# Will this change to a Trainium2 kernel pass its check?

The kernel runs 3 model parts in a row (tinystar, lstm, stablelm) on the 8 cores of one Trainium2 chip. It is written with Tile and Bass and kept as a source tree under src/, which a build step joins into one file. The check builds it, runs it in the instruction-level simulator with the race detector on, and compares the outputs with a reference. The source before the change passes.

## The change

~~~diff
--- a/src/late.py
+++ b/src/late.py
@@ -1,7 +1,7 @@
 from src.stablelm.layer import Attention
 from src.tinystar import handover
 LATE = """
-    d0 r0 x1 d1 k4  r1 x2 p0 d2 k2  s r2 d3 k2 b1 k2 b1  r3 b3 b1 o d4 b1  b1 r4 p2 b1  b1 p3 b1 b1 d5 r5 d6 p4
+    d0 r0 x1 d1 k3  r1 x2 p0 d2 k3  s r2 d3 k2 b1 k2 b1  r3 b3 b1 o d4 b1 k5 b1 r4 p2 b1  b1 p3 b1 b1 d5 r5 d6 p4
     b1 m6 y b2 p5  d7 r7 p6 v c b1 p7
 """
 def late_layers(core, lstm, keys, angles, y0, outs):
--- a/src/loads.py
+++ b/src/loads.py
@@ -12,13 +12,12 @@
     kv1, q1, o1, up1, down1 = tinystar.loads(ins, 1)
     return [
         kv0, q0,
-        Gate("kv0"), o0, *up0, *down0[:2], kv1, *down0[2:], keys[0], q1, keys[1], o1, keys[2],
-        Gate("kv1+"), up1[0], keys[3], *up1[1:], *down1[:3], *keys[4:6], down1[3], w_in, w_back, keys[6],
-        Gate("xt"), lstm_o, *keys[7:10],
-        Gate("state0"), *keys[10:12],
-        Gate("x1"), *keys[12:14],
-        Gate("state1"), *keys[14:],
-        Gate("rows"), sq, sk, sv, *values[0:2],
+        Gate("kv0"), o0, *up0, *down0[:2], kv1, *down0[2:], q1, o1,
+        Gate("kv1+"), *up1, *down1[:3], down1[3], w_in, w_back, *keys[:2],
+        Gate("xt"), lstm_o, *keys[2:6],
+        Gate("x1"), *keys[6:10],
+        Gate("x2"), *keys[10:12],
+        Gate("rows"), *keys[12:], sq, sk, sv, *values[0:2],
         Gate("state3"), so, *values[2:],
     ]
 
--- a/src/schedule.py
+++ b/src/schedule.py
@@ -41,15 +41,12 @@
                 first.append(lstm_weights.turn_gate_biases(core, "up"))
             elif norm == "a1":
                 core.stable_gains.turn("total")
-                keys.turn_groups(2, "SS")
-            elif norm == "m1":
-                keys.turn_groups(2, "SS")
         x, lstm_input = tinystar.run(core, x, load_rest, idle)
         y0 = handover.round_output(core, x)
         lstm_input.send_first(y0)
         keys.role = "late"
         core.nc.scalar.preload_act_table(ACT.Exp)
-        keys.turn_groups(2)
-        core.warm(5, "rows")
+        keys.turn_groups(1)
+        core.warm(8, "rows")
         late_layers(core, Lstm(core, *first, late[1], lstm_input), keys, late[2], y0, outs)
 
~~~

## Review

The diff moves key loads later, changes the late order's k tokens and removes turn_groups calls from the tinystar layers. This read is to find out how src/loads.py queues the loads.

~~~text
$ cat -n src/loads.py | sed -n '1,80p'
1	from src.common.stream import Gate
2	from src.lstm import weights as lstm
3	from src.stablelm import cache
4	from src.stablelm import weights as stablelm
5	from src.tinystar import weights as tinystar
6	def bulk(core, ins):
7	    keys = [cache.key_load(ins, g) for g in range(16)]
8	    values = [cache.value_load(ins, g) for g in range(16)]
9	    w_in, w_back, lstm_o = lstm.loads(ins, core.pid)
10	    sq, sk, sv, so = stablelm.loads(ins)
11	    kv0, q0, o0, up0, down0 = tinystar.loads(ins, 0)
12	    kv1, q1, o1, up1, down1 = tinystar.loads(ins, 1)
13	    return [
14	        kv0, q0,
15	        Gate("kv0"), o0, *up0, *down0[:2], kv1, *down0[2:], keys[0], q1, keys[1], o1, keys[2],
16	        Gate("kv1+"), up1[0], keys[3], *up1[1:], *down1[:3], *keys[4:6], down1[3], w_in, w_back, keys[6],
17	        Gate("xt"), lstm_o, *keys[7:10],
18	        Gate("state0"), *keys[10:12],
19	        Gate("x1"), *keys[12:14],
20	        Gate("state1"), *keys[14:],
21	        Gate("rows"), sq, sk, sv, *values[0:2],
22	        Gate("state3"), so, *values[2:],
23	    ]
~~~

The diff shows the whole late order string, but only the first line of its reader. This read is to find out how src/late.py parses the tokens k3, k2 and k5 and which calls each one makes.

~~~text
$ cat -n src/late.py | sed -n '1,80p'
1	from src.stablelm.layer import Attention
2	from src.tinystar import handover
3	LATE = """
4	    d0 r0 x1 d1 k4  r1 x2 p0 d2 k2  s r2 d3 k2 b1 k2 b1  r3 b3 b1 o d4 b1  b1 r4 p2 b1  b1 p3 b1 b1 d5 r5 d6 p4
5	    b1 m6 y b2 p5  d7 r7 p6 v c b1 p7
6	"""
7	def late_layers(core, lstm, keys, angles, y0, outs):
8	    attention = kept = last = None
9	    for piece in LATE.split():
10	        kind, _, value = piece[0], None, piece[1:]
11	        if kind == "d":
12	            lstm.drive(int(value))
13	        elif kind == "r":
14	            lstm.step(int(value))
15	        elif kind == "x":
16	            lstm.receive(int(value))
17	        elif kind == "m":
18	            everywhere, firsts = attention.open_outs()
19	            firsts = [lstm.open_rows(2, 5), lstm.open_rows(5, 8), *firsts]
20	            attention.exchange = last = lstm.step_with_last_exchange(int(value), everywhere, firsts)
21	        elif kind == "p":
22	            lstm.project(int(value))
23	        elif kind == "s":
24	            lstm.share()
25	            attention = Attention(core, keys, angles, lstm.early)
26	        elif kind == "k":
27	            keys.turn_groups(int(value), "SS" if attention else "VS")
28	        elif kind == "b":
29	            attention.emit(int(value))
30	        elif kind == "w":
31	            core.warm(int(value), "odd")
32	        elif kind == "o":
33	            kept = handover.send_output(core, y0)
34	        elif kind == "c":
35	            lstm.store_early(outs[1])
36	            handover.store_output(core, kept, outs[0])
37	        elif kind == "y":
38	            last.send_to_first({0: lstm.rows[:, 2:5, :]})
39	        elif kind == "v":
40	            lstm.store(outs[1])
41	    last.send_to_first({1: lstm.rows[:, 5:8, :], 2: attention.mine[:]})
42	    attention.store(outs[2])
43	    lstm.store(outs[1])
~~~

src/loads.py takes the key loads from src.stablelm's cache; the counts of the turn_groups calls and of the k tokens sum to 2+2+2+4+2+2+2=16 before and 1+3+3+2+2+5=16 after. This read is to find out where keys are stored and what a turn waits on.

~~~text
$ cat -n src/stablelm/cache.py | sed -n '1,80p'
1	from src.common.stream import Load
2	from src.common.types import BF16, P
3	from src.stablelm.config import GROUP_SEQS
4	from src.stablelm.plan import values_spot
5	def group(cache, g):
6	    view = cache[:, :, :, :].rearrange("b h (sh sl) e -> (h sh) b (sl e)", sl=4)
7	    return view[:, g * GROUP_SEQS : (g + 1) * GROUP_SEQS, :]
8	def flat(tile):
9	    return tile[:].rearrange("p b a n -> p b (a n)")
10	def key_load(ins, g):
11	    return Load(f"keys{g}", [P, GROUP_SEQS, 2, P], [(flat, group(ins["stablelm_k_past"], g))], "keys", 4096 * g)
12	def value_load(ins, g):
13	    return Load(f"values{g}", [P, GROUP_SEQS, 2, P], [(flat, group(ins["stablelm_v_past"], g))], *values_spot(g))
14	class Keys:
15	    def __init__(self, core, role):
16	        self.core, self.tiles, self.role = core, [], role
17	    def turn(self, engines="VS"):
18	        core, nc, g = self.core, self.core.nc, len(self.tiles)
19	        tile = core.stream.get(f"keys{g}", ahead=1)
20	        self.tiles.append(tile)
21	        for half in range(2):
22	            bank = core.arena.bank(self.role, [P, 4, 2, P], BF16, turn=half, name=f"keys_bank{g}{half}")
23	            for b in range(4):
24	                for a in range(2):
25	                    nc.tensor.transpose(bank[:, b, a, :], tile[:, 4 * half + b, a, :], core.consts.eye[:])
26	            copy = nc.vector.tensor_copy if engines[half] == "V" else nc.scalar.copy
27	            copy(tile[:, 4 * half : 4 * half + 4, :, :], bank[:])
28	    def turn_groups(self, n, engines="VS"):
29	        for _ in range(n):
30	            self.turn(engines)
~~~

src/loads.py imports Gate from src.common.stream. This read is to find out how the stream emits, which engine or queue issues the loads, how tiles are placed, and when a mark is set.

~~~text
$ cat -n src/common/stream.py | sed -n '1,80p'
1	from src.common.order import wait_for
2	from src.common.ring import SLOT, SLOTS
3	from src.common.types import BF16
4	SEMAPHORES = 12
5	IN_FLIGHT = 4
6	RUN = 4608
7	class Load:
8	    def __init__(self, name, shape, parts, spot=None, at=0, run=RUN):
9	        self.name, self.shape, self.parts, self.spot, self.at, self.run = name, shape, parts, spot, at, run
10	class Gate:
11	    def __init__(self, name):
12	        self.name = name
13	class Stream:
14	    def __init__(self, core, items):
15	        self.core, self.items, self.next, self.slot, self.count = core, list(items), 0, 0, 0
16	        self.landed = [core.tc.alloc_semaphore(f"landed{i}") for i in range(SEMAPHORES)]
17	        self.tiles, self.marks, self.gate, self.sections = {}, {}, None, []
18	    def open(self, name, marks):
19	        self.marks[name], self.marks[name + "+"] = marks
20	    def start(self, name):
21	        while name not in self.tiles:
22	            self._step()
23	    def run_ahead(self, count):
24	        for _ in range(count):
25	            if self.next == len(self.items) or (isinstance(self.items[self.next], Gate) and self.items[self.next].name not in self.marks):
26	                return
27	            self._step()
28	    def get(self, name, ahead=4):
29	        self.start(name)
30	        self.run_ahead(ahead)
31	        return self.tiles[name]
32	    def _step(self):
33	        item, core = self.items[self.next], self.core
34	        self.next += 1
35	        if isinstance(item, Gate):
36	            self.gate = self.marks[item.name]
37	            return
38	        if item.spot is None:
39	            spot, at = "ring", self.slot % SLOTS * SLOT
40	            self.slot += 1
41	        else:
42	            spot, at = item.spot, item.at
43	        tile = core.arena.tile(spot, item.shape, BF16, at=at, name=f"w_{item.name}")
44	        landed = self.landed[self.count % SEMAPHORES]
45	        self.count += 1
46	        done = {(landed, 16 * len(item.parts)): [tile[:]]}
47	        with core.tc.tile_critical(name=f"load_{item.name}", done=done) as section:
48	            for pick, source in item.parts:
49	                core.nc.sync.dma_start(out=pick(tile), in_=source, max_dma_last_dim=item.run).then_inc(landed, 16)
50	        if self.gate is not None:
51	            wait_for(core.tc, section, self.gate.ins.name, "bulk loads wait for the exchange")
52	        self.sections.append(section)
53	        if len(self.sections) > IN_FLIGHT:
54	            wait_for(core.tc, section, self.sections[-1 - IN_FLIGHT].name, "an exchange queues behind loads in flight")
55	        self.tiles[item.name] = tile
56	def whole(tile):
57	    return tile[:]
~~~

The gate names that the diff leaves are kv0, kv1+, xt, x1, x2, rows and state3. This search is to find out where src/ sets each mark and calls the stream.

~~~text
$ grep -rnE 'stream\.|\.mark\(|"x1"|"x2"|f"x\{|f"state\{|"rows"|"kv1\+"|"xt"' src
src/tinystar/handover.py:15:            self.tiles.append(core.arena.tile("xt", [P, 8, KT, n], BF16, at=at, name=f"xt{first}"))
src/tinystar/handover.py:32:                self.core.stream.open("xt", self.send(0, self.exchange))
src/tinystar/output.py:6:    w, nc = core.stream.get(f"o{i}"), core.nc
src/tinystar/layer.py:43:            core.stream.start("up01")
src/tinystar/project.py:21:    w = core.stream.get(f"kv{i}")
src/tinystar/project.py:29:    core.stream.open(f"kv{i}", exchange.send(mine[:], "R (j m) f -> S (R m) j f", sizes={"m": 16}))
src/tinystar/project.py:32:    w = core.stream.get(f"q{i}")
src/tinystar/plan.py:13:    ("rows", 9728),
src/tinystar/ffn.py:37:    ups = [core.stream.get(f"up{i}{j}", ahead=0) for j in range(HIDDEN // WIDTH)]
src/tinystar/ffn.py:38:    downs = [core.stream.get(f"down{i}{j}", ahead=0) for j in range(HIDDEN // WIDTH)]
src/tinystar/ffn.py:51:    core.stream.run_ahead(4)
src/schedule.py:22:        core.stream.start("q0")
src/schedule.py:27:        core.rows = Rows(core, "rows", tinystar_weights.row_vectors(ins), core.nc.scalar)
src/schedule.py:53:        core.warm(5, "rows")
src/lstm/step.py:41:            self.tile = core.arena.tile("state", [P, KT, SEQS], BF16, at=1536 * ((t + 1) % 2), name=f"state{t + 1}")
src/lstm/step.py:46:        self.core.stream.open(f"state{self.t}", self.exchange.send(mine[:], "R p f -> S p R f", part=self.part))
src/lstm/output.py:18:    bank = core.arena.bank("rows", [SEQS, P], F32, name=f"y1_{t}_bank")
src/lstm/output.py:25:    exchange = Exchange(core, [rows[:].rearrange("s r t u -> s r (t u)")], stream="rows")
src/lstm/output.py:28:    core.stream.open("rows", exchange.send(flat, "R (c j) f -> S (j c) R f", sizes={"c": 8}))
src/lstm/layer.py:12:        self.w_in, self.w_back, self.w_o = stream.get("w_in"), stream.get("w_back"), stream.get("lstm_o")
src/lstm/layer.py:23:        last = self.core.arena.tile("xt", [P, KT, SEQS], BF16, name="last_state")
src/lstm/layer.py:37:        self.core.stream.open(f"x{part}", self.input.send(part))
src/lstm/plan.py:3:    ("xt", 9216),
src/lstm/plan.py:10:BANKS = {"gates": (0, 1, 3), "rows": (3, 1, 1)}
src/loads.py:16:        Gate("kv1+"), up1[0], keys[3], *up1[1:], *down1[:3], *keys[4:6], down1[3], w_in, w_back, keys[6],
src/loads.py:17:        Gate("xt"), lstm_o, *keys[7:10],
src/loads.py:19:        Gate("x1"), *keys[12:14],
src/loads.py:21:        Gate("rows"), sq, sk, sv, *values[0:2],
src/stablelm/mix.py:20:    values = {g: core.stream.get(f"values{g}", ahead=0) for g in groups}
src/stablelm/output.py:14:    w, bank = core.stream.get("so"), core.arena.bank("late", [P, MINE], F32, name="y2_bank")
src/stablelm/project.py:33:    w = core.stream.get(f"s{name}", ahead=1)
src/stablelm/cache.py:19:        tile = core.stream.get(f"keys{g}", ahead=1)
src/stablelm/scores.py:36:        core.stream.start(f"values{GROUPS // 2 + GROUPS // 4 * half - 1}")
src/stablelm/scores.py:39:    core.stream.start("so")
~~~

stream.get at src/common/stream.py line 28 steps through gates, and line 36 needs an opened mark. Attention is imported from src.stablelm.layer, and late.py calls emit on it. This read is to find out which pieces emit advances and where keys are first read.

~~~text
$ cat -n src/stablelm/layer.py | sed -n '1,59p'
1	from src.common.types import BF16, F32, P
2	from src.stablelm import mix as mixing
3	from src.stablelm import project, softmax
4	from src.stablelm.config import HEAD, HEADS, MINE
5	from src.stablelm.scores import scores
6	from src.stablelm.output import mix_everywhere, output, rows_on_first, store_output
7	from src.stablelm.weights import cast_angles
8	class Attention:
9	    def __init__(self, core, keys, angles, rows):
10	        self.core, self.rows, self.every, self.exchange, self.mine = core, None, None, None, None
11	        self.pieces = task(self, core, keys, angles, rows)
12	    def emit(self, n=1):
13	        for _ in range(n):
14	            next(self.pieces)
15	    def open_outs(self):
16	        self.every, out = mix_everywhere(self.core)
17	        self.rows, slots = rows_on_first(self.core)
18	        return [out], [slots]
19	    def store(self, out):
20	        store_output(self.core, self.rows, out)
21	def task(layer, core, keys, angles, rows):
22	    arena, nc = core.arena, core.nc
23	    angles = cast_angles(core, angles)
24	    queries = project.cleared_queries(core)
25	    x = project.take_rows(core, rows)
26	    xn = project.normed(core, x)
27	    yield
28	    h = project.turned(core, xn)
29	    yield
30	    qk = arena.tile("qk", [P, 2, HEADS, HEAD], BF16, name="qk")
31	    bank = arena.bank("qk", [P, 2, MINE], F32, name="sqk_bank")
32	    for i, name in enumerate(("q", "k")):
33	        project.project(core, h, name, bank[:, i, :])
34	        yield
35	        project.rotated(core, bank[:, i, :], angles, qk[:, i, :, :], name)
36	    value = arena.bank("odd", [P, MINE], F32, name="sv_bank")
37	    project.project(core, h, "v", value[:])
38	    yield
39	    project.turned_queries(core, qk[:, 0, :, :], queries)
40	    yield
41	    v_new = arena.tile("v_new", [P, MINE], BF16, name="v_new")
42	    nc.vector.tensor_copy(v_new[:], value[:])
43	    new = project.new_scores(core, qk)
44	    yield
45	    s = yield from scores(core, keys, queries)
46	    weights, sums = softmax.cleared_weights(core)
47	    top = softmax.tops(core, s)
48	    yield
49	    negative, wide = softmax.maxima(core, top, new)
50	    yield
51	    spread = softmax.spread_maxima(core, wide)
52	    softmax.cache_weights(core, s, spread, weights, sums)
53	    diagonal = softmax.new_weights(core, new, negative)
54	    yield
55	    mix = yield from mixing.mixed(core, weights, sums, diagonal, v_new)
56	    layer.exchange.send(mix[:].rearrange("p i b -> p (i b)"), "R p f -> S p R f", part=1)
57	    yield
58	    layer.mine = output(core, x, layer.every)
59	    yield
~~~

The earlier list shows scores.py calling stream.start at lines 36 and 39. This read is to find out which key tiles the scores read and when, against the new k5.

~~~text
$ cat -n src/stablelm/scores.py | sed -n '1,40p'
1	from src.common.pipe import pipe
2	from src.common.types import F32, P
3	from src.stablelm.config import GROUP_SEQS, GROUPS, HEADS, SEQS
4	CHUNK, HALF = 32, 64
5	def quadrant(ap, h):
6	    return ap[32 * h : 32 * (h + 1)]
7	def score_half(core, keys, queries, out, half):
8	    arena, nc = core.arena, core.nc
9	    firsts = [HALF * half + CHUNK * n for n in range(HALF // CHUNK)]
10	    banks = [arena.bank("late", [P, CHUNK, 2, 2, HEADS], F32, turn=n, name=f"scores{b}") for n, b in enumerate(firsts)]
11	    with pipe(core, f"scores{half}") as body:
12	        for first, bank in zip(firsts, banks):
13	            for b in range(first, first + CHUNK):
14	                for a in range(2):
15	                    moving = queries[:, :, :, :, b].rearrange("p s i j -> p (s i j)")
16	                    stationary = keys.tiles[b // GROUP_SEQS][:, b % GROUP_SEQS, a, :]
17	                    target = bank[:, b - first, a, :, :].rearrange("p s h -> p (s h)")
18	                    last = nc.tensor.matmul(target, stationary, moving, start=True, stop=True)
19	            scored = body.step("tensor", last)
20	            body.finished("tensor", *keys.tiles[first // GROUP_SEQS : (first + CHUNK) // GROUP_SEQS])
21	            for engine in ("vector", "scalar"):
22	                body.wait(engine, "tensor", scored)
23	            for h in range(HEADS):
24	                source = quadrant(bank[:], h)[:, :, :, :, h].rearrange("p b a s -> p b (a s)")
25	                target = quadrant(out[:, first : first + CHUNK, :], h)
26	                if h % 2:
27	                    body.step("scalar", nc.scalar.copy(target, source))
28	                else:
29	                    body.step("vector", nc.vector.tensor_copy(target, source))
30	        body.finished("tensor", queries)
31	        body.finished("vector", out, *banks)
32	        body.finished("scalar", out, *banks)
33	def scores(core, keys, queries):
34	    out = core.arena.tile("scores", [P, SEQS, 4], F32, name="scores")
35	    for half in range(SEQS // HALF):
36	        core.stream.start(f"values{GROUPS // 2 + GROUPS // 4 * half - 1}")
37	        score_half(core, keys, queries, out, half)
38	        yield
39	    core.stream.start("so")
40	    return out
~~~

layer.py yields number scores half 0 as piece 8, and the b tokens up to the one after k5 sum 1+1+3+1+1+1=8, so k5 stands right before it. Key tiles are placed at 4096*g in the keys spot by src/stablelm/cache.py line 11. This read is to find out where src/stablelm/plan.py puts the values and which spots overlap.

~~~text
$ cat -n src/stablelm/plan.py | sed -n '1,38p'
1	FIXED = [("stable_gains_rows", 2048)]
2	WORK = [
3	    ("y0", 1536),
4	    ("values", 8192),
5	    ("sx", 2048),
6	    ("query_blocks", 2048),
7	    ("v_new", 512),
8	    ("scores", 2048),
9	    ("top", 256),
10	    ("spread_max", 512),
11	]
12	SHARED = {"weight_sums": "smix_all", "y2_mine": "v_new", "smix": "spread_max"}
13	WEIGHTS = {"sk": 0, "sv": 8192, "so": 55296, "sq": 63488}
14	GAP, GAP_BYTES = 16384, 20480
15	EARLY = [
16	    ("sxn", 2048),
17	    ("sh", 4096),
18	    ("qk", 1024),
19	    ("turning", 1024),
20	    ("product", 1024),
21	    ("angles_cast", 64),
22	]
23	LATE = [
24	    ("shifted", 2048),
25	    ("weight_blocks", 4096),
26	    ("new_diagonal", 1024),
27	    ("srec", 2048),
28	    ("smix_half", 2048),
29	    ("smix_all", 4096),
30	    ("y2", 4096),
31	]
32	BANKS = {"late": (5, 1, 2), "qk": (7, 1, 1), "odd": (4, 1, 1)}
33	def values_spot(group):
34	    if group < 2:
35	        return "values", 4096 * group
36	    if group < 4:
37	        return "ring", WEIGHTS["sq"] + 4096 * (group - 2)
38	    return ("ring", 4096 * (group - 4)) if group < 8 else ("keys", 4096 * (group - 8))
~~~

run_ahead in stream.py goes past a gate only when its mark is set, and a load without a spot takes the next ring slot. This search is to find out which spots sit in keys, late or ring.

~~~text
$ grep -rnE '"keys"|"ring"|"late"|BANKS =|SLOTS? =|SHARED =|turn_keys|stream=|collective\(|pipe_semaphores|Load\(' src
src/tinystar/layer.py:38:        core.warm(3, "turn_keys")
src/tinystar/plan.py:16:SHARED = {"const_raw": "hid", "kv": "mixed", "x_first": "mix", "gains_rows": "x", "y0t": "hid"}
src/tinystar/plan.py:17:BANKS = {
src/tinystar/plan.py:20:    "turn_keys": (2, 1, 2),
src/tinystar/weights.py:9:    kv = Load(f"kv{i}", [P, KT, 2 * HEAD], [
src/tinystar/weights.py:13:    q = Load(f"q{i}", [P, KT, WIDTH], [(whole, spread(w["q"]))])
src/tinystar/weights.py:14:    o = Load(f"o{i}", [P, KT, WIDTH], [(whole, w["o"].rearrange("(k p) n -> p k n", p=P))])
src/tinystar/weights.py:18:        ups.append(Load(f"up{i}{j}", [P, KT, WIDTH], [(whole, spread(w["up"][:, cut]))]))
src/tinystar/weights.py:19:        downs.append(Load(f"down{i}{j}", [P, KT, WIDTH], [(whole, spread(w["down"][cut, :]))]))
src/tinystar/ffn.py:8:BANKS = 4
src/schedule.py:37:        keys = Keys(core, "turn_keys")
src/schedule.py:50:        keys.role = "late"
src/common/transpose.py:11:    core.warm(3, "turn_keys")
src/common/pipe.py:7:        instruction.then_inc(self.core.pipe_semaphores[engine], 1)
src/common/pipe.py:12:            getattr(self.core.nc, engine).wait_ge(self.core.pipe_semaphores[other], value)
src/common/pipe.py:21:            done[core.pipe_semaphores[engine], value] = tiles
src/common/core.py:10:        self.pipe_semaphores = {e: tc.alloc_semaphore(f"pipe_{e}") for e in ENGINES}
src/common/stream.py:39:            spot, at = "ring", self.slot % SLOTS * SLOT
src/common/plan.py:8:BANKS = tinystar.BANKS | lstm.BANKS | stablelm.BANKS
src/common/plan.py:27:KEYS = lay(RING, [("ring", SLOT * SLOTS)])
src/common/plan.py:28:WORK = lay(KEYS, [("keys", 65536)])
src/common/ring.py:1:SLOT = 9216
src/common/ring.py:2:SLOTS = 8
src/common/exchange.py:18:    def __init__(self, core, outs=(), firsts=(), stream=None):
src/common/exchange.py:24:        self.manager = core.tc.collective(replica_groups=GROUP, shared_outs=shared, sems=2 * self.left, stream=stream, **ties)
src/lstm/output.py:25:    exchange = Exchange(core, [rows[:].rearrange("s r t u -> s r (t u)")], stream="rows")
src/lstm/plan.py:10:BANKS = {"gates": (0, 1, 3), "rows": (3, 1, 1)}
src/lstm/weights.py:12:        Load("w_in", [P, KT, 4, P], gate_blocks(ins["lstm_w_in"], pid), "ring", WEIGHTS["w_in"]),
src/lstm/weights.py:13:        Load("w_back", [P, KT, 4, P], gate_blocks(ins["lstm_w_back"], pid), "ring", WEIGHTS["w_back"]),
src/lstm/weights.py:14:        Load("lstm_o", [P, KT, P], [(whole, ins["lstm_w_o"][:, :].rearrange("(k p) n -> p k n", p=P))], "ring", WEIGHTS["lstm_o"]),
src/stablelm/mix.py:21:    bank = core.arena.bank("late", [P, HALF, 2, HEADS], F32, turn=half, name=f"smix{half}")
src/stablelm/output.py:14:    w, bank = core.stream.get("so"), core.arena.bank("late", [P, MINE], F32, name="y2_bank")
src/stablelm/project.py:19:    banks = [arena.bank("late", [P, BLOCKS // 2, SEQS], BF16, turn=j, name=f"sh_bank{j}") for j in range(2)]
src/stablelm/plan.py:12:SHARED = {"weight_sums": "smix_all", "y2_mine": "v_new", "smix": "spread_max"}
src/stablelm/plan.py:32:BANKS = {"late": (5, 1, 2), "qk": (7, 1, 1), "odd": (4, 1, 1)}
src/stablelm/plan.py:37:        return "ring", WEIGHTS["sq"] + 4096 * (group - 2)
src/stablelm/plan.py:38:    return ("ring", 4096 * (group - 4)) if group < 8 else ("keys", 4096 * (group - 8))
src/stablelm/weights.py:8:    out = [Load(f"s{k}", [P, KT, MINE], halves(k), "ring", WEIGHTS[f"s{k}"]) for k in ("q", "k", "v")]
src/stablelm/weights.py:10:    return out + [Load("so", [P, KT, MINE], [(whole, o)], "ring", WEIGHTS["so"])]
src/stablelm/cache.py:11:    return Load(f"keys{g}", [P, GROUP_SEQS, 2, P], [(flat, group(ins["stablelm_k_past"], g))], "keys", 4096 * g)
(43 lines in all)
~~~

Without key loads between, run_ahead reaches ring tiles sooner. This read is to find out the get order in src/tinystar/layer.py.

~~~text
$ cat -n src/tinystar/layer.py | sed -n '1,54p'
1	from concourse import bass
2	from src.common.types import BF16, F32, P
3	from src.common.exchange import Exchange
4	from src.tinystar.attend import Attention
5	from src.tinystar.config import HEAD, HEADS, LAYERS, TOKENS, WIDTH
6	from src.tinystar.handover import Input
7	from src.tinystar.project import keys_and_values, normed, queries
8	from src.tinystar.ffn import feed_forward
9	from src.tinystar.output import attention_output
10	def load_tokens(core, ins):
11	    raw = core.arena.tile("x_first", [P, WIDTH], BF16, name="x_first")
12	    rows = ins["tinystar_x"].rearrange("(m c) d -> c m d", c=8)
13	    core.nc.sync.dma_start(out=raw[:], in_=rows[bass.ds(core.pid, 1), :, :].squeeze(0))
14	    return raw
15	def padded(core):
16	    arena, nc = core.arena, core.nc
17	    qt = arena.tile("qt", [P, TOKENS * HEADS], BF16, name="qt")
18	    kt = [arena.tile("kt", [P, 8, P], BF16, at=2048 * v, name=f"kt{v}") for v in range(2)]
19	    core.vo = arena.tile("vo", [P, 8, P], BF16, name="vo")
20	    nc.gpsimd.memset(qt[HEAD:P, :], 0.0)
21	    for v in range(2):
22	        nc.gpsimd.memset(kt[v][HEAD:P, :, :], 0.0)
23	    nc.gpsimd.memset(kt[1][HEAD : HEAD + 3, :, :], 1.0)
24	    nc.gpsimd.memset(core.vo[:, :, HEAD : HEAD + 1], 1.0)
25	    return qt, kt
26	def run(core, x, load_rest, idle):
27	    raw, x = x, core.arena.tile("x", [P, WIDTH], F32, name="x")
28	    core.warm(26, "wide")
29	    for i in range(LAYERS):
30	        every = core.arena.tile("kv_all", [P, 8, 2 * HEAD], BF16, name=f"kv_all{i}")
31	        exchange = Exchange(core, [every[:]])
32	        before = None if i else lambda: core.gains.turn("total")
33	        h = normed(core, x if i else raw, i, "g_a", "b_a", f"a{i}", before)
34	        if i == 0:
35	            core.nc.scalar.copy(x[:], raw[:])
36	            qt, kt = padded(core)
37	        keys_and_values(core, i, h, every, exchange)
38	        core.warm(3, "turn_keys")
39	        queries(core, i, h, qt)
40	        attention = Attention(core, i, qt, kt)
41	        if i == 0:
42	            core.consts.cast("step", "spread", "split")
43	            core.stream.start("up01")
44	            load_rest()
45	        attention.take(every)
46	        mix = attention.run()
47	        attention_output(core, i, x, mix)
48	        if i == LAYERS - 1:
49	            lstm_input = Input(core)
50	        idle(f"m{i}")
51	        h = normed(core, x, i, "g_m", "b_m", f"m{i}")
52	        feed_forward(core, i, x, h)
53	        idle(f"a{i + 1}")
54	    return x, lstm_input
~~~

The earlier list shows ffn.py getting ups and downs with ahead 0 and run_ahead(4) at line 51. This read is to find out where the weights are read relative to those steps.

~~~text
$ cat -n src/tinystar/ffn.py | sed -n '1,51p'
1	from src.common.matmul import accumulate
2	from src.common.pipe import pipe
3	from src.common.types import ACT, ALU, BF16, F32, P
4	from src.tinystar.config import HIDDEN, KT, TOKENS, WIDTH
5	from src.tinystar.output import HALVES
6	BLOCKS = HIDDEN // P
7	PER_BANK = 3
8	BANKS = 4
9	def up(core, body, i, h, weights, hid, banks, group):
10	    nc, bank = core.nc, banks[group % BANKS]
11	    body.wait("tensor", "scalar", PER_BANK * (group + 1 - BANKS))
12	    for n in range(PER_BANK):
13	        j = PER_BANK * group + n
14	        columns = weights[j // KT][:].rearrange("p k (q j) -> p k j q", j=KT)[:, :, j % KT, :]
15	        last = accumulate(nc, bank[:, n, :], [(columns[:, k, :], h[:, k, :]) for k in range(KT)])
16	    body.wait("scalar", "tensor", body.step("tensor", last))
17	    for n in range(PER_BANK):
18	        j = PER_BANK * group + n
19	        bias = core.gains.at("b_up", HIDDEN // WIDTH * i + j // KT, j % KT)
20	        body.step("scalar", nc.scalar.activation(hid[:, j, :], bank[:, n, :], ACT.Gelu_apprx_tanh, bias=bias))
21	def down(core, body, i, weights, hid, bank, x, lo, hi, first):
22	    nc = core.nc
23	    for k in range(BLOCKS):
24	        if first and k % PER_BANK == 0:
25	            body.wait("tensor", "scalar", k + PER_BANK)
26	        last = nc.tensor.matmul(bank[:], hid[:, k, :], weights[k // KT][:, k % KT, lo:hi], start=k == 0, stop=False)
27	        if not first and k % KT == KT - 1:
28	            body.step("tensor", last)
29	            body.finished("tensor", weights[k // KT])
30	    ones, bias = core.consts.ones[0:1, 0:TOKENS], core.rows.at("b_down", WIDTH * i + lo, hi - lo)
31	    last = nc.tensor.matmul(bank[:], ones, bias, start=False, stop=True)
32	    body.wait("vector", "tensor", body.step("tensor", last))
33	    body.step("vector", nc.vector.tensor_tensor(x[:, lo:hi], x[:, lo:hi], bank[:], ALU.add))
34	def feed_forward(core, i, x, h):
35	    arena = core.arena
36	    hid = arena.tile("hid", [P, BLOCKS, TOKENS], BF16, name=f"hid{i}")
37	    ups = [core.stream.get(f"up{i}{j}", ahead=0) for j in range(HIDDEN // WIDTH)]
38	    downs = [core.stream.get(f"down{i}{j}", ahead=0) for j in range(HIDDEN // WIDTH)]
39	    banks = [arena.bank("up", [P, PER_BANK, TOKENS], F32, turn=n, name=f"up{i}_bank{n}") for n in range(BANKS)]
40	    sums = [arena.bank("queries", [P, WIDTH // 2], F32, turn=n, name=f"down{i}_bank{n}") for n in range(2)]
41	    with pipe(core, f"ffn{i}") as body:
42	        for group in range(BLOCKS // PER_BANK):
43	            up(core, body, i, h, ups, hid, banks, group)
44	            if group % 2:
45	                body.finished("tensor", ups[group // 2])
46	        for n, (lo, hi) in enumerate(HALVES):
47	            down(core, body, i, downs, hid, sums[n], x, lo, hi, n == 0)
48	        body.finished("tensor", h, hid, core.consts.ones, core.rows.tile)
49	        body.finished("scalar", core.gains.tile, *banks)
50	        body.finished("vector", x, *sums)
51	    core.stream.run_ahead(4)
~~~

run_ahead(4) follows the ffn pipe. Key loads no longer use up steps in between. This read is to find out whether kv loads take ring slots in src/tinystar/weights.py.

~~~text
$ cat -n src/tinystar/weights.py | sed -n '1,26p'
1	from src.common.stream import Load, whole
2	from src.common.types import P
3	from src.tinystar.config import HEAD, HIDDEN, KT, WIDTH
4	CHUNKS = HIDDEN // WIDTH
5	def spread(ap):
6	    return ap.rearrange("(p k) n -> p k n", p=P)
7	def loads(ins, i):
8	    w = {k: ins[f"tinystar_w_{k}"][i] for k in ("q", "k", "v", "o", "up", "down")}
9	    kv = Load(f"kv{i}", [P, KT, 2 * HEAD], [
10	        (lambda t: t[:, :, 0:HEAD], spread(w["k"])),
11	        (lambda t: t[:, :, HEAD : 2 * HEAD], spread(w["v"])),
12	    ], spot="wkv")
13	    q = Load(f"q{i}", [P, KT, WIDTH], [(whole, spread(w["q"]))])
14	    o = Load(f"o{i}", [P, KT, WIDTH], [(whole, w["o"].rearrange("(k p) n -> p k n", p=P))])
15	    ups, downs = [], []
16	    for j in range(CHUNKS):
17	        cut = slice(j * WIDTH, (j + 1) * WIDTH)
18	        ups.append(Load(f"up{i}{j}", [P, KT, WIDTH], [(whole, spread(w["up"][:, cut]))]))
19	        downs.append(Load(f"down{i}{j}", [P, KT, WIDTH], [(whole, spread(w["down"][cut, :]))]))
20	    return kv, q, o, ups, downs
21	def column_vectors(ins):
22	    up = ins["tinystar_b_up"][:, :].rearrange("l (u n) -> (l u) n", u=CHUNKS)
23	    return [(k, ins[f"tinystar_{k}"][:, :]) for k in ("g_a", "b_a", "g_m", "b_m")] + [("b_up", up)]
24	def row_vectors(ins):
25	    flat = lambda k: ins[f"tinystar_{k}"][:, :].rearrange("l n -> (l n)").unsqueeze(0)
26	    return [(k, flat(k)) for k in ("b_k", "b_v", "b_q", "b_o", "b_down")]
~~~

The read of weights.py shows kv in spot wkv, so kv takes no ring slot. Does the changed kernel pass the check?

## Verdict

1. The change moves key loads later, drops gates state0 and state1, adds x2, and delays turns: 1+3+3+2+2+5=16, so each group is turned once.
2. Ring overwrite weighs most, since run_ahead spends no steps on keys before down13. Slots are 9216 bytes, kv lies in wkv. After ffn0, q1 and o1 are stepped and kv1+ stops the run. q1's get steps the gate and up10 to up12; o1's get steps up13 and down10 to down12. down12 takes slot 2 after q1's reads; down13 takes slot 3 in ffn1 after o1's. w_in, w_back and lstm_o, in the ring too, are stepped after the ffn1 pipe.
3. Gates: send_first opens xt before the first turn, whose ahead step reaches it. x1, x2, rows and state3 are opened by x1, x2, s and r3 before loads behind them are needed; an early run_ahead returns at a closed gate.
4. k5 follows seven b pieces; piece 8 is score half 0, so 16 groups are turned.
5. k5 steps values1, the gate, so, values2 and values3; sq was read in piece 3. values4 to values7 over sk and sv come in piece 8, and values8 on after half 0.
6. Loads on one landed semaphore stand 12 apart, chained by 4.

Forecast: passes.

## The check

~~~text
tile_stack_tinystar_lstm_stablelm.py: 44 modules, 1512 lines
Relative error of output 0 in the simulator: 4.516e-03
Relative error of output 1 in the simulator: 4.833e-03
Relative error of output 2 in the simulator: 5.910e-03
1 passed
~~~

## What the pass rests on

The check passed, so the named hazards did not fire. The step count ahead of o1 is exact: one more step would place down13 in slot 3, where o1 lies. This read is to find out where src/tinystar/output.py reads o1 after its get.

~~~text
$ cat -n src/tinystar/output.py | sed -n '1,12p'
1	from src.common.matmul import accumulate, columns
2	from src.common.types import ALU, F32, P
3	from src.tinystar.config import PAIRS, TOKENS, WIDTH
4	HALVES = columns(WIDTH, WIDTH // 2)
5	def attention_output(core, i, x, mix):
6	    w, nc = core.stream.get(f"o{i}"), core.nc
7	    core.warm(6, "total")
8	    for turn, (lo, hi) in enumerate(HALVES):
9	        bank = core.arena.bank("queries", [P, WIDTH // 2], F32, turn=turn, name=f"o{i}_bank{turn}")
10	        pairs = [(mix[:, k, :], w[:, k, lo:hi]) for k in range(PAIRS)]
11	        accumulate(nc, bank[:], pairs + [(core.consts.ones[0:1, 0:TOKENS], core.rows.at("b_o", WIDTH * i + lo, hi - lo))])
12	        nc.vector.tensor_tensor(x[:, lo:hi], x[:, lo:hi], bank[:], ALU.add)
~~~

This search is to find out which lines of the docs page say what happens to an older tile when a new tile takes its bytes.

~~~text
$ grep -rnE 'offset=|offset: int|same bytes|overlapping tile|released when|waiting for tile slot' docs/trainium-docs/programming-models/02-tile.md
(library or docs, not printed)
~~~

This search is to find out which lines of lib/concourse describe tile with an offset.

~~~text
$ grep -rnE 'offset: .*None|`offset|offset=.*(release|wait|overlap)|overlap.*offset' lib/concourse
(library or docs, not printed)
~~~

output.py reads o1 at line 11 after the get at line 6. The docs page says at line 48, of tiles placed with offset=, that a first write waits for the last use of tiles written earlier on its bytes. This search is to find out how a manual schedule orders such a wait.

~~~text
$ grep -rnE 'manual_schedule|traced order|[Ww]aiting for a tile|tile slot|last use|Deadlock' docs/trainium-docs/programming-models/02-tile.md
(library or docs, not printed)
~~~

The search of the docs page pointed at lines 48 to 65 for tiles with an offset. This read is to find out what those lines say of a tile used after a newer tile took its bytes.

~~~text
$ cat -n docs/trainium-docs/programming-models/02-tile.md | sed -n '46,66p'
(library or docs, not printed)
~~~

The docs page says, of tiles placed with offset=, that a first write waits for the last use of older tiles on its bytes, and, of a manual schedule, that the compile ends in a deadlock where, on an engine which it orders, the slot that one instruction waits for is freed only by a later one on that engine. An early ring load likely just waits, so one step more likely passes. Does the build stop when the late key turns, 16 of them now, keep their early banks?

With the role late, the key turns write banks 5 and 6. With turn_keys (first bank 2, two slots) they write banks 2 and 3. Token d2 drives gates2 into bank 2 (gates: first bank 0, three slots), and r2 adds the recurrent matmuls there after k3 and s. Between them k3 transposes keys into a bank at bank 2 on the tensor engine. That first write should wait for gates2's last use, which comes no earlier than r2, so the build should find a deadlock.

~~~diff
--- a/src/schedule.py
+++ b/src/schedule.py
@@ -44,7 +44,7 @@
         x, lstm_input = tinystar.run(core, x, load_rest, idle)
         y0 = handover.round_output(core, x)
         lstm_input.send_first(y0)
-        keys.role = "late"
+        keys.role = "turn_keys"
         core.nc.scalar.preload_act_table(ACT.Exp)
         keys.turn_groups(1)
         core.warm(8, "rows")
~~~

Deadlock at the build is likely: the scheduler should report the tensor engine waiting for the tile slot of a keys_bank at bank 2, held by gates2 until r2, so the simulator should never run the 8 cores.

~~~text
tile_stack_tinystar_lstm_stablelm.py: 44 modules, 1512 lines
E   concourse.bass_interp.DeadlockException: Deadlock detected!
E   Tile keys_bank40_2190 (needed by I-2191, InstMatmult from src/stablelm/cache.py:25) is waiting for a slot of tag 'offset=4096 bytes=2048 bufs=1 align_bytes=32' of pool 'banks' (bufs=1); all of that tag's slots are held by gates2_2160.
E   If the tiles on a line above must be live at the same time, raise bufs= for their tag or give some of them another tag.
E   If tiles on the same bytes must be live at the same time, give one of them other bytes, for example with offset= or a larger ring window.
Core 0 deadlocked waiting for tile slot keys_bank40_2190 (space=PSUM, bytes=262144, tag=Some("offset=4096 bytes=2048 bufs=1 align_bytes=32_banks_98")) in I-2191
(cores stuck: [0]; every core's waits and its program are in check.log)
1 failed
~~~

## Why

The changed kernel passed with all 16 key groups turned under role "late", PSUM banks 5 and 6; the gates take banks 0 to 2. With only the role in src/schedule.py set to "turn_keys", banks 2 and 3, the build stopped: keys_bank40, needed by the transpose in src/stablelm/cache.py line 25, waited for a slot held by gates2. Group 4 is the first of the second k3, between d2, which drives gates2, and r2, which still uses it. That run bears out the bank choice, which the diff left alone for turns between d2 and r2. No run isolates the ring order in src/loads.py, gate x2 or the place of k5.

In these runs, key turns between d2 and r2 held in banks apart from gates2 and stopped the build in a bank still held by gates2.

Read before the verdict: src/loads.py:1-80, src/late.py:1-80, src/stablelm/cache.py:1-80, src/common/stream.py:1-80, src/stablelm/layer.py:1-59, src/stablelm/scores.py:1-40, src/stablelm/plan.py:1-38, src/tinystar/layer.py:1-54, src/tinystar/ffn.py:1-51, src/tinystar/weights.py:1-26.
